# Will this change to a Trainium2 kernel pass its check?

The kernel runs 3 model parts in a row (dcn, ernie, nllbd) on the 8 cores of one Trainium2 chip. It is written with Tile and Bass and kept as a source tree under src/, which a build step joins into one file. The check builds it, runs it in the instruction-level simulator with the race detector on, and compares the outputs with a reference. The source before the change passes.

## The change

~~~diff
--- a/src/common/weave.py
+++ b/src/common/weave.py
@@ -3,7 +3,7 @@
         self.now = 0.0
     def until(self, when: float, share: float = 0.0):
         yield 0.0, max(0.0, when - self.now), share
-REST = 2.5
+REST = 1.7
 LEAST = 1.8
 class Fill:
     def __init__(self, clock: Clock, chain):
--- a/src/ernie/plan.py
+++ b/src/ernie/plan.py
@@ -48,8 +48,8 @@
         Slot("ernie.wk", (P, KD, P), BF16, "dcn.in", qkv),
         Slot("ernie.wv", (P, KD, P), BF16, "dcn.in", qkv),
         *(Slot(f"ernie.wo.{i}", (P, ALL_HEADS // 4, D), BF16, "dcn.c2" if i < 2 else "ernie.norm", "ernie.o.b") for i in range(4)),
-        Slot("ernie.wg", (P, KD, HIDDEN), BF16, "dcn.c2", "ernie.up.b"),
-        Slot("ernie.wu", (P, KD, HIDDEN), BF16, "dcn.c2", "ernie.up.b"),
+        Slot("ernie.wg", (P, KD, HIDDEN), BF16, "ernie.norm", "ernie.up.b"),
+        Slot("ernie.wu", (P, KD, HIDDEN), BF16, "ernie.norm", "ernie.up.b"),
         Slot("ernie.wd", (P, KH, D), BF16, "dcn.c2", last),
         Slot("ernie.cs", (P, 2, BLOCKS, 64), BF16, "dcn.in", "ernie.norm"),
         Slot("ernie.cs2", (P, 2, BLOCKS, 64, 2), BF16, "ernie.norm", "ernie.norm"),
--- a/src/plan.py
+++ b/src/plan.py
@@ -31,9 +31,9 @@
         *d["c0"], *d["cols"],
         *held("dcn.x", d["d1"][:1]), *d["d1"][1:], *d["c1"], *d["d2"], *d["d3"], *d["rows"], *d["c2"],
         *e["cols"], *e["rope"], *e["heads"], *n["vectors"][:1], *e["out"][:2],
-        *held("ernie.hT.a", e["out"][2:], n["vectors"][1:]),
-        *held("ernie.mix.a", e["up"]),
-        *held("ernie.h2T.a", e["down"], n["memory"], n["narrow"]),
+        *held("ernie.hT.a", e["out"][2:], e["up"]),
+        *held("ernie.mix.a", n["vectors"][1:], e["down"]),
+        *held("ernie.h2T.a", n["memory"], n["narrow"]),
         *held("nllbd.in", n["own"], n["mlp"][:1]),
         *held("nllbd.mix.own", n["cross"], n["mlp"][1:]),
     ]
--- a/src/schedule.py
+++ b/src/schedule.py
@@ -68,23 +68,23 @@
     yield from stage("ernie.qkv.a", qkv.run(kit, kit.ring(4, 4), A))
     yield from stage("ernie.attn.a", attention.attend(kit, A, kit.ring(4, 2), kit.ring(6, 1), kit.ring(7, 1)))
     y0.send(1)
+    for name in ("wg", "wu"):
+        scale_rows(kit, kit.sb(f"ernie.{name}"), 8, "ernie_g_m", kit.nc.scalar.mul)
     yield from landed("ernie.mix.in.a", 9.5)
     kit.net.window(8.0)
     yield from stage("ernie.o.a", oproj.run(kit, high, A))
     y0.send(2)
-    for name in ("wg", "wu"):
-        scale_rows(kit, kit.sb(f"ernie.{name}"), 8, "ernie_g_m", kit.nc.vector.tensor_scalar_mul)
     kit.vec.cast("nllbd.direct")
     yield from landed("ernie.h2T.all.a", 9.5)
     kit.net.window(12.0)
     yield from stage("ernie.up.a", mlp.up(kit, high, A))
     yield from stage("ernie.down.a", mlp.down(kit, high, A))
     y0.own()
-    yield from landed("ernie.part.in.a", 16.0)
+    yield from landed("ernie.part.in.a", 11.0)
     yield from stage("ernie.out.a", ernie_leave.run(kit, high, A))
     yield from stage("nllbd.in", nllbd_enter.run(kit))
     y0.send(2)
-    yield from landed("nllbd.in", 3.0)
+    yield from landed("nllbd.in", 5.0)
     kit.net.window(13.0)
     yield 0.0, 1.5
     yield from narrow.norm(kit, high, kit.sb("nllbd.in"), "a")
@@ -108,9 +108,9 @@
     y1.own()
     y1.finish()
     yield from landed("nllbd.hid.all", 6.0)
-    kit.net.window(99.0)
     yield from stage("nllbd.down", nllbd_mlp.down(kit, high))
     yield from stage("nllbd.out", nllbd_leave.send(kit))
+    kit.net.window(99.0)
     yield from landed("nllbd.last.all", 6.0)
     nllbd_leave.finish(kit)
 def filling_chain(kit):
~~~

## Review

The change alters REST in weave.py, the opening moments of ernie.wg and ernie.wu, the load order in src/plan.py, and, in src/schedule.py, the place and engine of one scale_rows loop, two landed shares and the place of one window call. How does the schedule read up to line 75?

~~~text
$ cat -n src/schedule.py | sed -n '1,75p'
1	from src import plan
2	from src.common import consts, exchange, outputs
3	from src.common.kit import Kit
4	from src.common.mm import scale_rows, warm
5	from src.common.vectors import Vectors
6	from src.common.weave import Fill, weave
7	from src.dcn import cross, deep, tail
8	from src.dcn import enter as dcn_enter
9	from src.ernie import attention, mlp, oproj, qkv, rope
10	from src.ernie import enter as ernie_enter
11	from src.ernie import leave as ernie_leave
12	from src.ernie.config import A, B
13	from src.nllbd import attend, memory, narrow, residual
14	from src.nllbd import enter as nllbd_enter
15	from src.nllbd import leave as nllbd_leave
16	from src.nllbd import mlp as nllbd_mlp
17	OUTPUTS = {"out0": 8, "out1.a": A.count} | {f"out1.b{j}": 1 for j in range(B.count)}
18	def run(tc, ins, outs) -> None:
19	    with tc.sbuf_pool(name="sbuf", bufs=1) as sbuf, tc.psum_pool(name="psum", bufs=1) as psum, tc.manual_schedule():
20	        kit = Kit(tc, ins, outs, sbuf, psum, plan.STAGES, plan.slots(), plan.loads())
21	        kit.vec = Vectors(kit, plan.GROUPS)
22	        landings = {name: kit.sb(name)[:] for name in plan.LANDINGS}
23	        landings |= {name: outputs.landing(kit, name, blocks) for name, blocks in OUTPUTS.items()}
24	        with exchange.opened(kit, landings) as kit.net:
25	            dcn(kit)
26	            kit.fill = Fill(kit.clock, filling_chain(kit))
27	            weave(kit.clock, long_chain(kit), kit.fill, lambda us: warm(kit, us), kit.end_long)
28	            print("CLOCK", [(n, round(t, 1)) for n, t in kit.log], "end", round(kit.clock.now, 1))
29	        kit.enter("end")
30	def dcn(kit) -> None:
31	    consts.make(kit)
32	    dcn_enter.load(kit)
33	    kit.enter("dcn.in")
34	    warm(kit, 5.0)
35	    dcn_enter.turned(kit, kit.ring(1, 4))
36	    warm(kit, 1.0)
37	    kit.vec.turn("dcn.cols", kit.ring(1, 1))
38	    kit.enter("dcn.c0")
39	    cross.run(kit, 0, kit.ring(0, 2))
40	    kit.enter("dcn.d1")
41	    deep.first(kit, kit.ring(2, 4))
42	    kit.enter("dcn.c1")
43	    cross.run(kit, 1, kit.ring(0, 2))
44	    kit.enter("dcn.d2")
45	    deep.second(kit, kit.ring(2, 2))
46	    kit.enter("dcn.d3")
47	    sums = deep.last(kit, kit.ring(4, 4))
48	    kit.enter("dcn.c2")
49	    tail.cross(kit, kit.ring(0, 4))
50	    tail.norm(kit)
51	    tail.finish(kit, sums)
52	def long_chain(kit):
53	    high, landed = kit.ring(6, 2), kit.net.landed
54	    y0 = outputs.Output(kit, "out0", 0, 0, OUTPUTS["out0"], kit.sb("dcn.y")[:])
55	    y1 = outputs.Output(kit, "out1.a", 1, A.cols.start, A.count, kit.sb("ernie.y.a")[:])
56	    def stage(name: str, chain):
57	        kit.enter(name)
58	        yield from chain
59	    yield from stage("ernie.norm", ernie_enter.run(kit, kit.ring(0, 4)))
60	    kit.vec.turn("ernie.cols", kit.ring(6, 1))
61	    for name in ("wk", "wq", "wv"):
62	        scale_rows(kit, kit.sb(f"ernie.{name}"), 8, "ernie_g_a", kit.nc.scalar.mul)
63	    rope.tables(kit, kit.ring(2, 2))
64	    kit.vec.turn("nllbd.turned", kit.ring(7, 1))
65	    yield 2.0, 0.0
66	    yield from landed("ernie.hT.all.a")
67	    kit.net.window(12.0)
68	    yield from stage("ernie.qkv.a", qkv.run(kit, kit.ring(4, 4), A))
69	    yield from stage("ernie.attn.a", attention.attend(kit, A, kit.ring(4, 2), kit.ring(6, 1), kit.ring(7, 1)))
70	    y0.send(1)
71	    yield from landed("ernie.mix.in.a", 9.5)
72	    kit.net.window(8.0)
73	    yield from stage("ernie.o.a", oproj.run(kit, high, A))
74	    y0.send(2)
75	    for name in ("wg", "wu"):
~~~

Old lines 75 on scaled wg and wu after oproj and y0.send(2); the change scales them before the wait on ernie.mix.in.a. What does the rest of the schedule do, with the filling chain and its order?

~~~text
$ cat -n src/schedule.py | sed -n '75,150p'
75	    for name in ("wg", "wu"):
76	        scale_rows(kit, kit.sb(f"ernie.{name}"), 8, "ernie_g_m", kit.nc.vector.tensor_scalar_mul)
77	    kit.vec.cast("nllbd.direct")
78	    yield from landed("ernie.h2T.all.a", 9.5)
79	    kit.net.window(12.0)
80	    yield from stage("ernie.up.a", mlp.up(kit, high, A))
81	    yield from stage("ernie.down.a", mlp.down(kit, high, A))
82	    y0.own()
83	    yield from landed("ernie.part.in.a", 16.0)
84	    yield from stage("ernie.out.a", ernie_leave.run(kit, high, A))
85	    yield from stage("nllbd.in", nllbd_enter.run(kit))
86	    y0.send(2)
87	    yield from landed("nllbd.in", 3.0)
88	    kit.net.window(13.0)
89	    yield 0.0, 1.5
90	    yield from narrow.norm(kit, high, kit.sb("nllbd.in"), "a")
91	    yield from stage("nllbd.qkv", narrow.qkv(kit, high))
92	    yield from stage("nllbd.attn", attend.own(kit, high))
93	    y0.send(2)
94	    yield from landed("nllbd.mix.own", 9.0)
95	    kit.net.window(18.0)
96	    yield from stage("nllbd.o", residual.run(kit, high, "o", kit.sb("nllbd.in")))
97	    yield from stage("nllbd.cq", narrow.norm(kit, high, kit.sb("nllbd.x"), "c"))
98	    yield from narrow.cross_q(kit, high)
99	    yield from stage("nllbd.cattn", attend.cross(kit, high))
100	    y0.send(1)
101	    y1.send(1)
102	    yield from landed("nllbd.mix.cross", 4.0)
103	    kit.net.window(14.0)
104	    yield from stage("nllbd.co", residual.run(kit, high, "co", kit.sb("nllbd.x")))
105	    yield from stage("nllbd.up", narrow.norm(kit, high, kit.sb("nllbd.x"), "m"))
106	    yield from nllbd_mlp.up(kit, high)
107	    y0.finish()
108	    y1.own()
109	    y1.finish()
110	    yield from landed("nllbd.hid.all", 6.0)
111	    kit.net.window(99.0)
112	    yield from stage("nllbd.down", nllbd_mlp.down(kit, high))
113	    yield from stage("nllbd.out", nllbd_leave.send(kit))
114	    yield from landed("nllbd.last.all", 6.0)
115	    nllbd_leave.finish(kit)
116	def filling_chain(kit):
117	    low, most, landed = kit.ring(0, 4), kit.ring(0, 5), kit.net.landed
118	    def stage(name: str, chain, light: bool = False):
119	        kit.fill.light = light
120	        yield 0.0, 0.0
121	        kit.enter(name)
122	        yield from chain
123	    yield from landed("ernie.hT.all.b")
124	    yield from stage("ernie.qkv.b", qkv.run(kit, low, B))
125	    yield from stage("ernie.attn.b", attention.attend(kit, B, kit.ring(0, 4), kit.ring(4, 1), kit.ring(5, 1)))
126	    yield from stage("nllbd.mem", memory.run(kit, low), light=True)
127	    yield from landed("ernie.mix.in.b")
128	    yield from stage("ernie.o.b", oproj.run(kit, most, B))
129	    kit.fill.light = True
130	    yield from landed("ernie.h2T.all.b")
131	    yield from stage("ernie.up.b", mlp.up(kit, most, B), light=True)
132	    yield from stage("ernie.down.b", mlp.down(kit, most, B), light=True)
133	    yield from landed("ernie.part.in.b")
134	    yield from stage("ernie.out.b", ernie_leave.run(kit, most, B))
135	    kit.enter("end.fill")
136	    last = [outputs.Output(kit, f"out1.b{j}", 1, B.cols.start + 128 * j, 1, kit.sb("ernie.y.b")[16 * j : 16 * j + 16, :]) for j in range(B.count)]
137	    for do in (outputs.Output.send, outputs.Output.own, outputs.Output.finish):
138	        for part in last:
139	            do(part)
~~~

The plan of stages and loads decides when wg and wu arrive. What are STAGES, the load list and the meaning of held in src/plan.py?

~~~text
$ cat -n src/plan.py | sed -n '1,70p'
1	from dataclasses import replace
2	from src.common import consts
3	from src.common.arena import Stage
4	from src.dcn import plan as dcn
5	from src.ernie import plan as ernie
6	from src.nllbd import plan as nllbd
7	LONG = [
8	    ("dcn.in", 0, 8), ("dcn.c0", 8, 13), ("dcn.d1", 12, 22), ("dcn.c1", 21, 27), ("dcn.d2", 26, 36),
9	    ("dcn.d3", 35, 40), ("dcn.c2", 39, 52), ("ernie.norm", 51, 63), ("ernie.qkv.a", 60, 69),
10	    ("ernie.attn.a", 66, 82), ("ernie.o.a", 79, 98), ("ernie.up.a", 96, 106), ("ernie.down.a", 103, 125),
11	    ("ernie.out.a", 122, 127), ("nllbd.in", 124, 138), ("nllbd.qkv", 135, 140), ("nllbd.attn", 137, 151),
12	    ("nllbd.o", 148, 156), ("nllbd.cq", 153, 162), ("nllbd.cattn", 159, 170), ("nllbd.co", 167, 175),
13	    ("nllbd.up", 172, 189), ("nllbd.down", 186, 191), ("nllbd.out", 188, 207), ("end", 204, 207),
14	]
15	FILL = [
16	    ("ernie.qkv.b", 69, 90), ("ernie.attn.b", 87, 120), ("nllbd.mem", 117, 143), ("ernie.o.b", 140, 162),
17	    ("ernie.up.b", 159, 185), ("ernie.down.b", 182, 203), ("ernie.out.b", 200, 207), ("end.fill", 204, 207),
18	]
19	STAGES = [Stage(*s) for s in LONG] + [Stage(*s, fills=True) for s in FILL]
20	FIRST, LAST = "dcn.in", "end"
21	GROUPS = [*dcn.GROUPS, *ernie.GROUPS, *nllbd.GROUPS]
22	LANDING = "dcn.in"
23	LANDINGS = [s.name for s in (*dcn.landings(LANDING), *ernie.landings(LANDING), *nllbd.landings(LANDING))]
24	def slots():
25	    shared = [*consts.slots(FIRST, LAST, "ernie.qkv.b"), *(slot for group in GROUPS for slot in group.slots())]
26	    return shared + dcn.slots() + dcn.landings(LANDING) + ernie.slots() + ernie.landings(LANDING) + nllbd.slots() + nllbd.landings(LANDING)
27	def loads():
28	    d, e, n = dcn.loads(), ernie.loads(), nllbd.loads()
29	    held = lambda event, *groups: [replace(load, after=event) for group in groups for load in group]
30	    return [
31	        *d["c0"], *d["cols"],
32	        *held("dcn.x", d["d1"][:1]), *d["d1"][1:], *d["c1"], *d["d2"], *d["d3"], *d["rows"], *d["c2"],
33	        *e["cols"], *e["rope"], *e["heads"], *n["vectors"][:1], *e["out"][:2],
34	        *held("ernie.hT.a", e["out"][2:], n["vectors"][1:]),
35	        *held("ernie.mix.a", e["up"]),
36	        *held("ernie.h2T.a", e["down"], n["memory"], n["narrow"]),
37	        *held("nllbd.in", n["own"], n["mlp"][:1]),
38	        *held("nllbd.mix.own", n["cross"], n["mlp"][1:]),
39	    ]
~~~

The shown lines give: the changed plan puts the up loads under event ernie.hT.a, the rest of vectors and down under ernie.mix.a, and memory and narrow under ernie.h2T.a. Which slots, GROUPS and loads does ernie/plan.py declare, and where is ernie_g_m?

~~~text
$ cat -n src/ernie/plan.py | sed -n '1,80p'
1	from src.common.arena import Slot
2	from src.common.dims import BF16, CORES, D, F32, HALF, KD, P
3	from src.common.stream import blocks
4	from src.common.vectors import Group
5	from src.ernie import rope
6	from src.ernie.config import A, ALL_HEADS, B, BLOCKS, HEADS, HIDDEN, MINE, TOKENS
7	GROUPS = [Group("ernie.cols", "turned", {"ernie_g_a": D, "ernie_g_m": D}, "dcn.in", "ernie.norm", "ernie.o.a")]
8	KH = HIDDEN // P
9	def chunk_slots(c) -> list[Slot]:
10	    at = lambda name: f"ernie.{name}.{c.name}"
11	    return [
12	        Slot(at("hT"), (P, KD, c.share), BF16, "ernie.norm", "ernie.norm"),
13	        Slot(at("raw"), (P, c.tokens), BF16, at("qkv"), at("qkv"), copies=3),
14	        Slot(at("rope"), (P, c.tokens), BF16, at("qkv"), at("qkv"), copies=4),
15	        Slot(at("vT"), (P, c.tokens), BF16, at("qkv"), at("qkv")),
16	        Slot(at("p"), (P, 1, TOKENS) if c.fills else (P, HEADS, c.tokens), BF16, at("attn"), at("attn"), copies=4 if c.fills else 2),
17	        Slot(at("pT"), (P, c.first + c.count, HEADS, P), BF16, at("attn"), at("attn"), copies=2),
18	        Slot(at("sm"), (P, 3, HEADS), F32, at("attn"), at("attn"), copies=4),
19	        Slot(at("mix"), (P, CORES, HEADS, c.share), BF16, at("attn"), at("attn")),
20	        Slot(at("x1T"), (P, KD, c.share), F32, at("o"), at("out")),
21	        Slot(at("sq"), (P, KD, c.share), BF16, at("o"), at("o")),
22	        Slot(at("ms"), (c.share, 1), F32, at("o"), at("o")),
23	        Slot(at("diag"), (c.share, c.share), F32, at("o"), at("o")),
24	        Slot(at("rstd"), (P, c.share), F32, at("o"), at("o")),
25	        Slot(at("h2T"), (P, KD, c.share), BF16, at("o"), at("o")),
26	        Slot(at("th"), (P, c.tokens), F32, at("up"), at("up"), copies=2),
27	        Slot(at("act"), (P, c.tokens), F32, at("up"), at("up"), copies=2),
28	        Slot(at("hidT"), (P, KH, c.tokens), BF16, at("up"), at("down")),
29	        Slot(at("part"), (P, CORES, KD, c.share), BF16, at("down"), at("down")),
30	        Slot(at("yT"), (P, KD, c.share), BF16, at("out"), at("out")),
31	        Slot(at("y"), (c.share, D), BF16, at("out"), "end" if c is A else "end.fill"),
32	    ]
33	def landings(born: str) -> list[Slot]:
34	    out = []
35	    for c in (A, B):
36	        at = lambda name: f"ernie.{name}.{c.name}"
37	        out += [
38	            Slot(at("hT.all"), (P, CORES, KD, c.share), BF16, born, at("qkv")),
39	            Slot(at("mix.in"), (P, CORES, HEADS, c.share), BF16, born, at("o")),
40	            Slot(at("h2T.all"), (P, CORES, KD, c.share), BF16, born, at("up")),
41	            Slot(at("part.in"), (P, CORES, KD, c.share), BF16, born, at("out")),
42	        ]
43	    return out
44	def slots() -> list[Slot]:
45	    qkv, attn, last = "ernie.qkv.b", "ernie.attn.b", "ernie.down.b"
46	    return chunk_slots(A) + chunk_slots(B) + [
47	        Slot("ernie.wq", (P, KD, HEADS * P), BF16, "dcn.in", qkv),
48	        Slot("ernie.wk", (P, KD, P), BF16, "dcn.in", qkv),
49	        Slot("ernie.wv", (P, KD, P), BF16, "dcn.in", qkv),
50	        *(Slot(f"ernie.wo.{i}", (P, ALL_HEADS // 4, D), BF16, "dcn.c2" if i < 2 else "ernie.norm", "ernie.o.b") for i in range(4)),
51	        Slot("ernie.wg", (P, KD, HIDDEN), BF16, "dcn.c2", "ernie.up.b"),
52	        Slot("ernie.wu", (P, KD, HIDDEN), BF16, "dcn.c2", "ernie.up.b"),
53	        Slot("ernie.wd", (P, KH, D), BF16, "dcn.c2", last),
54	        Slot("ernie.cs", (P, 2, BLOCKS, 64), BF16, "dcn.in", "ernie.norm"),
55	        Slot("ernie.cs2", (P, 2, BLOCKS, 64, 2), BF16, "ernie.norm", "ernie.norm"),
56	        Slot("ernie.cosT", (P, TOKENS), BF16, "ernie.norm", qkv),
57	        Slot("ernie.sinT", (P, TOKENS), BF16, "ernie.norm", qkv),
58	        Slot("ernie.y0T", (P, KD, MINE), BF16, "ernie.norm", "ernie.o.b"),
59	        Slot("ernie.junk", (P, HALF), BF16, "dcn.c2", "dcn.c2"),
60	        Slot("ernie.ss", (P, 2), F32, "dcn.c2", "ernie.norm"),
61	        Slot("ernie.diag", (P, MINE), F32, "ernie.norm", "ernie.norm"),
62	        Slot("ernie.rstd", (P, MINE), F32, "ernie.norm", "ernie.norm"),
63	        Slot("ernie.qT", (P, HEADS, TOKENS), BF16, "ernie.qkv.a", attn),
64	        Slot("ernie.kT", (P, TOKENS), BF16, "ernie.qkv.a", attn),
65	        Slot("ernie.v", (P, BLOCKS, P), BF16, "ernie.qkv.a", attn),
66	    ]
67	def loads():
68	    heads = [blocks("ernie.wq", "ernie_w_q", KD, 0, HEADS * P), blocks("ernie.wk", "ernie_w_k", KD, 0, P), blocks("ernie.wv", "ernie_w_v", KD, 0, P)]
69	    return {
70	        "cols": [g.load() for g in GROUPS],
71	        "rope": [rope.load()],
72	        "heads": heads,
73	        "out": [blocks(f"ernie.wo.{i}", "ernie_w_o", ALL_HEADS // 4, 0, D, row=i * 4 * P) for i in range(4)],
74	        "up": [blocks("ernie.wg", "ernie_w_gate", KD, 0, HIDDEN), blocks("ernie.wu", "ernie_w_up", KD, 0, HIDDEN)],
75	        "down": [blocks("ernie.wd", "ernie_w_down", KH, 0, D)],
76	    }
~~~

Hazards so far: placement overlap of wg and wu from ernie.norm, a load queued before its slot is born, a scalar queue block at scale_rows, and window or landed counts. The arena module is imported by src/plan.py line 3. How does arena.py place slots?

~~~text
$ cat -n src/common/arena.py | sed -n '1,80p'
1	from dataclasses import dataclass
2	from src.common.dims import BANK, BANKS, P, size_of
3	ALIGN = 32
4	MARGIN = 10.0
5	OVERLAP = 4.0
6	@dataclass(frozen=True)
7	class Stage:
8	    name: str
9	    start: float
10	    end: float
11	    fills: bool = False
12	@dataclass(frozen=True)
13	class Slot:
14	    name: str
15	    shape: tuple
16	    dtype: object
17	    born: str
18	    dies: str
19	    copies: int = 1
20	    @property
21	    def stride(self) -> int:
22	        n = size_of(self.dtype)
23	        for d in self.shape[1:]:
24	            n *= d
25	        return -(-n // ALIGN) * ALIGN
26	    @property
27	    def nbytes(self) -> int:
28	        return self.stride * self.copies
29	def place(slots: list[Slot], stages: list[Stage]) -> tuple[dict[str, int], int]:
30	    at = {s.name: (i, s) for i, s in enumerate(stages)}
31	    life = {}
32	    for s in slots:
33	        (a, born), (b, dies) = at[s.born], at[s.dies]
34	        assert s.name not in life and born.start <= dies.end, s.name
35	        life[s.name] = (a, born, b, dies)
36	    def before(x, y) -> bool:
37	        (_, _, end, dies), (start, born, _, _) = x, y
38	        if dies.fills == born.fills:
39	            return end < start and dies.end <= born.start + OVERLAP
40	        return dies.end + MARGIN <= born.start
41	    def apart(x, y) -> bool:
42	        return before(x, y) or before(y, x)
43	    done: list[tuple[int, int, tuple]] = []
44	    offsets = {}
45	    for slot in sorted(slots, key=lambda s: (-s.nbytes, life[s.name][0], life[s.name][2])):
46	        mine = life[slot.name]
47	        busy = sorted((lo, hi) for lo, hi, other in done if not apart(mine, other))
48	        start = 0
49	        for lo, hi in busy:
50	            if start + slot.nbytes <= lo:
51	                break
52	            start = max(start, hi)
53	        offsets[slot.name] = start
54	        done.append((start, start + slot.nbytes, mine))
55	    return offsets, max(hi for _, hi, _ in done)
56	class Ring:
57	    def __init__(self, arena: "Arena", first: int, count: int):
58	        assert first + count <= BANKS
59	        self.arena, self.first, self.count, self.turn = arena, first, count, 0
60	    def next(self, shape, dtype, name: str = "ps"):
61	        nbytes = size_of(dtype)
62	        for d in shape[1:]:
63	            nbytes *= d
64	        wide = -(-nbytes // BANK)
65	        if self.turn % self.count + wide > self.count:
66	            self.turn = 0
67	        bank = self.first + self.turn % self.count
68	        self.turn = (self.turn + wide) % self.count
69	        return self.arena.bank(bank, shape, dtype, name)
70	class Arena:
71	    def __init__(self, sbuf, psum, slots: list[Slot], stages: list[Stage], limit: int):
72	        self.sbuf, self.psum = sbuf, psum
73	        self.slots = {s.name: s for s in slots}
74	        self.offsets, self.total = place(slots, stages)
75	        assert self.total <= limit, f"the plan takes {self.total} bytes of a partition, {limit} are there"
76	        self.tiles: dict[tuple[str, int], object] = {}
77	    def sb(self, name: str, copy: int = 0):
78	        slot = self.slots[name]
79	        copy %= slot.copies
80	        if (name, copy) not in self.tiles:
~~~

In stream.py, when is a held load issued, on which queue, and does an unborn slot at the head hold back those behind it?

~~~text
$ cat -n src/common/stream.py | sed -n '1,70p'
1	from dataclasses import dataclass
2	from concourse import mybir
3	from src.common.dims import spans
4	RING = 12
5	PACKET = 1 << 18
6	@dataclass(frozen=True)
7	class Load:
8	    slot: str
9	    parts: tuple
10	    after: str = ""
11	class Stream:
12	    def __init__(self, kit, loads: list[Load]):
13	        self.kit, self.waiting, self.count = kit, list(loads), 0
14	        self.sems = [kit.tc.alloc_semaphore(f"stream{i}") for i in range(RING)]
15	        self.seen: dict[str, object] = {}
16	    def pump(self) -> None:
17	        kit = self.kit
18	        while self.waiting:
19	            load = self.waiting[0]
20	            if not kit.born(load.slot) or (load.after and load.after not in self.seen):
21	                return
22	            self.waiting.pop(0)
23	            self.issue(load)
24	    def issue(self, load: Load) -> None:
25	        kit, tile, sem = self.kit, self.kit.sb(load.slot), self.sems[self.count % RING]
26	        self.count += 1
27	        parts = [(part(tile), source(kit)) for part, source in load.parts]
28	        parts = [piece for out, src in parts for piece in packets(out, src)]
29	        with kit.tc.tile_critical(name=load.slot.replace(".", "_"), done={(sem, 16 * len(parts)): [tile]}):
30	            for out, src in parts:
31	                kit.nc.sync.dma_start(out=out, in_=src).then_inc(sem, 16)
32	            section = kit.tc.active_crit_inst
33	        if load.after and self.seen[load.after]:
34	            sync = mybir.DependencyInfo(mybir.DependencyClass.Sync, mybir.DependencyReason.DATA)
35	            kit.tc.add_manual_dep(section, self.seen[load.after], sync, reason="load held back for an exchange")
36	    def event(self, name: str, inst=None) -> None:
37	        self.seen[name] = inst.ins.name if inst is not None else ""
38	        self.pump()
39	def packets(out, src) -> list:
40	    if out.shape[0] != 128 or len(out.shape) < 3:
41	        return [(out, src)]
42	    step = max(1, PACKET * out.shape[1] // out.nbytes())
43	    return [(out[:, a : a + n], src[:, a : a + n]) for a, n in spans(out.shape[1], step)]
44	def whole(slot: str, source, after: str = "") -> Load:
45	    return Load(slot, ((lambda tile: tile[:], source),), after)
46	def blocks(slot: str, name: str, k_tiles: int, first: int, width: int, row: int = 0) -> Load:
47	    def source(kit):
48	        rows = kit.ins[name][row : row + k_tiles * 128, first : first + width]
49	        return rows.rearrange("(k p) n -> p k n", p=128)
50	    return whole(slot, source)
51	def runs(slot: str, name: str) -> Load:
52	    return whole(slot, lambda kit: kit.ins[name].rearrange("(p k) n -> p k n", p=128))
~~~

place in arena.py separates slots by stage index and declared times with OVERLAP within one chain, and by declared times plus MARGIN across chains; Stream.pump issues loads in strict list order on nc.sync. The change cuts one landed share from 16.0 to 11.0, raises another from 3.0 to 5.0 and moves a window call after nllbd_leave.send. Where in src are landed and window defined, and where are window and event used?

~~~text
$ grep -rnE 'window|def landed|\.event\(|born\(' src
src/ernie/mlp.py:12:            landed = (lambda inst: kit.event(f"ernie.h2T.{c.name}", inst)) if m == i == 0 else None
src/ernie/qkv.py:16:        landed = (lambda inst: kit.event(f"ernie.hT.{c.name}", inst)) if i == 0 else None
src/ernie/oproj.py:12:        landed = (lambda inst: kit.event(f"ernie.mix.{c.name}", inst)) if n == 0 else None
src/nllbd/enter.py:7:    kit.event("nllbd.in", bn(kit, kit.sb("nllbd.in"), TOKENS, "nllbd", 0))
src/nllbd/residual.py:14:            kit.event("nllbd.mix.own", first)
src/schedule.py:67:    kit.net.window(12.0)
src/schedule.py:72:    kit.net.window(8.0)
src/schedule.py:79:    kit.net.window(12.0)
src/schedule.py:88:    kit.net.window(13.0)
src/schedule.py:95:    kit.net.window(18.0)
src/schedule.py:103:    kit.net.window(14.0)
src/schedule.py:111:    kit.net.window(99.0)
src/dcn/enter.py:12:    kit.event("dcn.x", last)
src/common/kit.py:32:    def born(self, slot: str) -> bool:
src/common/kit.py:35:        self.stream.event(name, inst)
src/common/stream.py:20:            if not kit.born(load.slot) or (load.after and load.after not in self.seen):
src/common/exchange.py:22:        self.rings_free, self.window_end = 0.0, 0.0
src/common/exchange.py:24:    def window(self, microseconds: float) -> None:
src/common/exchange.py:25:        self.window_end = self.kit.clock.now + microseconds
src/common/exchange.py:29:        return self.kit.long_done or start + self.landings[name].nbytes() / RATE < self.window_end
src/common/exchange.py:49:    def landed(self, name: str, share: float = 0.0):
~~~

The grep placed window and landed in src/common/exchange.py lines 22 to 49. How do they choose the moment of sending, and which semaphores do the exchanges count on?

~~~text
$ cat -n src/common/exchange.py | sed -n '1,80p'
1	from contextlib import contextmanager
2	from concourse import mybir
3	from concourse.libnrt import get_dma_mask_from_physical
4	from concourse.replica_groups import PhysicalAddress, logical_to_physical_core_id
5	from src.common.dims import CORES, GROUPS
6	POOL = mybir.EngineType.Pool
7	FIXED, RATE = 3.0, 0.15e6
8	ALL_ENGINES = 16
9	def address(arm, rank: int):
10	    logical = arm.logical - arm.logical % CORES + rank
11	    return PhysicalAddress.from_phys(logical_to_physical_core_id(logical, arm.node_id_4), node_id=arm.node_id_4)
12	def target(arm, rank: int) -> dict:
13	    pa = address(arm, rank)
14	    return {"pid": pa.pnc, "routing_id": pa.rid, "dma_engine_mask": get_dma_mask_from_physical(arm.pa.phys, pa.phys)}
15	def incoming(arm, rank: int) -> int:
16	    return get_dma_mask_from_physical(address(arm, rank).phys, arm.pa.phys).bit_count()
17	class Exchange:
18	    def __init__(self, kit, cc, landings: dict):
19	        self.kit, self.cc, self.landings = kit, cc, landings
20	        self.sem = dict(zip(landings, cc.sems, strict=True))
21	        self.arrival: dict[str, float] = {}
22	        self.rings_free, self.window_end = 0.0, 0.0
23	        self.deferred: list = []
24	    def window(self, microseconds: float) -> None:
25	        self.window_end = self.kit.clock.now + microseconds
26	        self._send_deferred()
27	    def _fits(self, name: str) -> bool:
28	        start = max(self.kit.clock.now, self.rings_free)
29	        return self.kit.long_done or start + self.landings[name].nbytes() / RATE < self.window_end
30	    def _send_deferred(self) -> None:
31	        while self.deferred and self._fits(self.deferred[0][0]):
32	            name, src, form = self.deferred.pop(0)
33	            self._broadcast(name, src, False, **form)
34	    def _broadcast(self, name: str, src, fill: bool, **form) -> None:
35	        if fill:
36	            self.deferred.append((name, src, form))
37	            self._send_deferred()
38	            return
39	        out, sem = self.landings[name], self.sem[name]
40	        inc = self.cc.remote_dma_broadcast_einops(out, src, remote_sem=sem, **form)
41	        self.cc.wait_inc(sem, inc, acquire=[out])
42	        start = max(self.kit.clock.now, self.rings_free)
43	        self.rings_free = start + out.nbytes() / RATE
44	        self.arrival[name] = self.rings_free + FIXED
45	    def gather(self, name: str, src, pattern: str, sizes=None, fill: bool = False) -> None:
46	        self._broadcast(name, src, fill, repeat=pattern, sizes=sizes)
47	    def scatter(self, name: str, src, pattern: str, sizes=None, fill: bool = False) -> None:
48	        self._broadcast(name, src, fill, rearrange=pattern, sizes=sizes)
49	    def landed(self, name: str, share: float = 0.0):
50	        while name not in self.arrival:
51	            self._send_deferred()
52	            assert name in self.arrival or not self.kit.long_done, f"{name} is never sent"
53	            if name not in self.arrival:
54	                yield 0.0, 1.0, 0.0
55	        yield from self.kit.clock.until(self.arrival[name], share)
56	    def swap_pairs(self, name: str, pieces: list) -> None:
57	        out, sem = self.landings[name], self.sem[name]
58	        for arm in self.kit.tc.SwitchCoreId([POOL]):
59	            for piece, src in pieces:
60	                self.cc.remote_dma(piece(out), src, remote_sem=sem, **target(arm, arm.logical % CORES ^ 1))
61	        self.cc.wait_inc(sem, ALL_ENGINES * len(pieces), acquire=[out])
62	    def to_first(self, name: str, piece, src) -> None:
63	        out, sem = self.landings[name], self.sem[name]
64	        for arm in self.kit.tc.SwitchCoreId([POOL]):
65	            rank = arm.logical % CORES
66	            if rank:
67	                self.cc.remote_dma(piece(out, rank), src, remote_sem=sem, **target(arm, 0))
68	        self.rings_free = max(self.kit.clock.now, self.rings_free) + (CORES - 1) * src.nbytes() / RATE
69	    def end_first(self, name: str, pieces: int) -> None:
70	        out, sem = self.landings[name], self.sem[name]
71	        for arm in self.kit.tc.SwitchCoreId([POOL]):
72	            if arm.logical % CORES == 0:
73	                self.cc.wait_inc(sem, pieces * sum(incoming(arm, r) for r in range(1, CORES)), acquire=[out])
74	@contextmanager
75	def opened(kit, landings: dict):
76	    with kit.tc.collective(replica_groups=GROUPS, shared_outs=list(landings.values()), sems=len(landings)) as cc:
77	        yield Exchange(kit, cc, landings)
~~~

The REST constant lies in src/common/weave.py and falls from 2.5 to 1.7, below LEAST at 1.8. How does weave use REST, LEAST and share to interleave the two chains?

~~~text
$ cat -n src/common/weave.py | sed -n '1,80p'
1	class Clock:
2	    def __init__(self):
3	        self.now = 0.0
4	    def until(self, when: float, share: float = 0.0):
5	        yield 0.0, max(0.0, when - self.now), share
6	REST = 2.5
7	LEAST = 1.8
8	class Fill:
9	    def __init__(self, clock: Clock, chain):
10	        self.clock, self.chain, self.light, self.ready = clock, chain, False, 0.0
11	    def spend(self, budget: float, end: float, only_light: bool) -> None:
12	        while budget > 0.0 and self.ready < max(end, self.clock.now + 0.1) and not (only_light and not self.light):
13	            self.clock.now = max(self.clock.now, self.ready)
14	            unit = next(self.chain, None)
15	            if unit is None:
16	                return
17	            busy, gap, *network = unit
18	            if network:
19	                self.ready = self.clock.now + gap
20	            else:
21	                budget -= busy + gap
22	                self.clock.now += busy + gap
23	def weave(clock: Clock, long, fill: Fill, warm, at_end) -> None:
24	    for busy, gap, *share in long:
25	        clock.now += busy
26	        end = clock.now + gap
27	        if share:
28	            fill.spend(share[0], end, False)
29	        elif gap >= LEAST:
30	            fill.spend(gap, end, True)
31	        warm(end - clock.now - REST)
32	        clock.now = max(clock.now, end)
33	    at_end()
34	    fill.spend(1e9, 1e9, False)
~~~

The order of loads changes between wg and wu and the nllbd vectors after the first; for wd only the hold changes, from ernie.h2T.a to ernie.mix.a. Which loads, slots and lives does nllbd/plan.py declare?

~~~text
$ cat -n src/nllbd/plan.py | sed -n '1,80p'
1	from src.common.arena import Slot
2	from src.common.dims import BF16, CORES, D, F32, KD, P
3	from src.common.stream import blocks, runs, whole
4	from src.common.vectors import Group
5	from src.nllbd.config import ALL_HIDDEN, HEADS, HIDDEN, MEM_BLOCKS, MEMORY, TOKENS
6	GROUPS = [
7	    Group("nllbd.turned", "turned", {f"nllbd_b_{n}": P for n in ("q", "k", "cq", "ck")}, "dcn.in", "ernie.norm", "nllbd.cq"),
8	    Group(
9	        "nllbd.direct", "direct", {**{f"nllbd_{v}_{n}": D for n in "acm" for v in "gb"}, "nllbd_b_up": HIDDEN}, "ernie.qkv.a", "ernie.up.a", "nllbd.up"
10	    ),
11	    Group("nllbd.rows", "row", {"nllbd_b_cv": P, "nllbd_b_v": P, "nllbd_b_o": D, "nllbd_b_co": D, "nllbd_b_down": P}, "ernie.qkv.a", "", "nllbd.down"),
12	]
13	KH = HIDDEN // P
14	def slots() -> list[Slot]:
15	    narrow = {"wq": "qkv", "wk": "qkv", "wv": "qkv", "wcq": "cq", "wck": "mem", "wcv": "mem"}
16	    return [Slot(f"nllbd.{n}", (P, KD, P), BF16, "ernie.o.a" if last != "mem" else "ernie.up.a", f"nllbd.{last}") for n, last in narrow.items()] + [
17	        Slot("nllbd.wo", (P, KD, D), BF16, "nllbd.in", "nllbd.o"),
18	        Slot("nllbd.wco", (P, KD, D), BF16, "nllbd.o", "nllbd.co"),
19	        Slot("nllbd.wup", (P, KD, HIDDEN), BF16, "nllbd.in", "nllbd.up"),
20	        Slot("nllbd.wd", (P, CORES, KH, P), BF16, "nllbd.o", "nllbd.down"),
21	        Slot("nllbd.mem", (P, MEM_BLOCKS, D), BF16, "ernie.up.a", "nllbd.mem"),
22	        Slot("nllbd.memT", (P, KD, MEMORY), BF16, "nllbd.mem", "nllbd.mem"),
23	        Slot("nllbd.ckT", (P, MEMORY), BF16, "nllbd.mem", "nllbd.cattn"),
24	        Slot("nllbd.cv", (P, MEM_BLOCKS, P), BF16, "nllbd.mem", "nllbd.cattn"),
25	        Slot("nllbd.x", (TOKENS, D), F32, "nllbd.o", "nllbd.out"),
26	        Slot("nllbd.stat", (TOKENS, 2, 6), F32, "nllbd.in", "nllbd.up"),
27	        Slot("nllbd.mv", (TOKENS, 2), F32, "nllbd.in", "nllbd.up"),
28	        Slot("nllbd.rstd", (TOKENS, 1), F32, "nllbd.in", "nllbd.up"),
29	        Slot("nllbd.h", (TOKENS, D), BF16, "nllbd.in", "nllbd.up"),
30	        Slot("nllbd.hT", (P, KD, TOKENS), BF16, "nllbd.in", "nllbd.up"),
31	        Slot("nllbd.qT", (P, TOKENS), BF16, "nllbd.qkv", "nllbd.cattn"),
32	        Slot("nllbd.kT", (P, TOKENS), BF16, "nllbd.qkv", "nllbd.attn"),
33	        Slot("nllbd.v", (TOKENS, P), BF16, "nllbd.qkv", "nllbd.attn"),
34	        Slot("nllbd.p", (TOKENS, HEADS, MEMORY), BF16, "nllbd.attn", "nllbd.cattn"),
35	        Slot("nllbd.pT", (P, HEADS, MEM_BLOCKS, TOKENS), BF16, "nllbd.attn", "nllbd.cattn"),
36	        Slot("nllbd.sm", (TOKENS, 3, HEADS), F32, "nllbd.attn", "nllbd.cattn"),
37	        Slot("nllbd.mix", (P, TOKENS), BF16, "nllbd.attn", "nllbd.cattn"),
38	        Slot("nllbd.hidT", (P, KH, TOKENS), BF16, "nllbd.up", "nllbd.up"),
39	        Slot("nllbd.last", (TOKENS, P), BF16, "nllbd.down", "nllbd.out"),
40	        Slot("nllbd.y", (TOKENS, D), BF16, "nllbd.out", "nllbd.out"),
41	    ]
42	def landings(born: str) -> list[Slot]:
43	    return [
44	        Slot("nllbd.in", (P, D), BF16, born, "nllbd.o"),
45	        Slot("nllbd.mix.own", (P, CORES, TOKENS), BF16, born, "nllbd.o"),
46	        Slot("nllbd.mix.cross", (P, CORES, TOKENS), BF16, born, "nllbd.co"),
47	        Slot("nllbd.hid.all", (P, CORES, KH, TOKENS), BF16, born, "nllbd.down"),
48	        Slot("nllbd.last.all", (TOKENS, CORES, P), BF16, born, "nllbd.out"),
49	    ]
50	def loads():
51	    wd = lambda kit: kit.ins["nllbd_w_down"].rearrange("(r p c) n -> p r c n", p=P, c=KH)
52	    mem = lambda kit: kit.ins["nllbd_mem"].rearrange("(b p) d -> p b d", p=P)
53	    assert ALL_HIDDEN == CORES * HIDDEN
54	    memory = [runs("nllbd.wck", "nllbd_w_ck"), runs("nllbd.wcv", "nllbd_w_cv"), whole("nllbd.mem", mem)]
55	    narrow = [runs(f"nllbd.w{n}", f"nllbd_w_{n}") for n in ("q", "k", "v", "cq")]
56	    return {
57	        "vectors": [g.load() for g in GROUPS],
58	        "memory": memory,
59	        "narrow": narrow,
60	        "own": [blocks("nllbd.wo", "nllbd_w_o", KD, 0, D)],
61	        "cross": [blocks("nllbd.wco", "nllbd_w_co", KD, 0, D)],
62	        "mlp": [runs("nllbd.wup", "nllbd_w_up"), whole("nllbd.wd", wd)],
63	    }
~~~

The schedule takes scale_rows and warm from mm.py. What does each do, and does warm take the clock or a shared PSUM bank, now that REST is smaller?

~~~text
$ cat -n src/common/mm.py | sed -n '1,60p'
1	from src.common.dims import F32, HALF, P
2	CYCLE = 1 / 1950
3	LEAST = 0.026
4	WARM_BANK = 5
5	def busy(count: int, columns: int) -> float:
6	    return count * max(LEAST, columns * CYCLE)
7	def accumulate(nc, out, pairs, first: bool = True, last: bool = True):
8	    done, pairs = [], list(pairs)
9	    for i, (lhsT, rhs) in enumerate(pairs):
10	        done.append(nc.tensor.matmul(out, lhsT=lhsT, rhs=rhs, start=first and i == 0, stop=last and i == len(pairs) - 1))
11	    return done[0]
12	def in_units(nc, out, pairs, columns: int, unit: float = 0.9, started=None):
13	    pairs = list(pairs)
14	    step = max(1, round(unit / busy(1, columns)))
15	    for a in range(0, len(pairs), step):
16	        part = pairs[a : a + step]
17	        first = accumulate(nc, out, part, a == 0, a + step >= len(pairs))
18	        if started and a == 0:
19	            started(first)
20	        yield busy(len(part), columns), 0.0
21	def turn(kit, ps, src, rows: int) -> None:
22	    kit.nc.tensor.transpose(out=ps, in_=src, identity=kit.sb("ident")[:rows, :rows])
23	def channel_major(kit, ring, weight, k_tiles: int, n_tiles: int, rhs, tokens: int, evict, per_bank: int = 0) -> None:
24	    per_bank = per_bank or max(1, HALF // tokens)
25	    for n0 in range(0, n_tiles, per_bank):
26	        ps = ring.next((P, per_bank, tokens), F32)
27	        for n in range(n0, min(n0 + per_bank, n_tiles)):
28	            accumulate(kit.nc, ps[:, n - n0, :], [(weight(k, n), rhs(k)) for k in range(k_tiles)])
29	        for n in range(n0, min(n0 + per_bank, n_tiles)):
30	            evict(n, ps[:, n - n0, :])
31	def token_major(kit, ps, lhsT, k_tiles: int, weight, rows=()):
32	    nc, ones = kit.nc, kit.sb("ones")
33	    tokens = ps.shape[0]
34	    pairs = [(ones[:1, :tokens], row) for row in rows] + [(lhsT(k), weight(k)) for k in range(k_tiles)]
35	    return accumulate(nc, ps, pairs)
36	def scale_rows(kit, weight, k_tiles: int, gain: str, multiply) -> None:
37	    for k in range(k_tiles):
38	        multiply(weight[:, k, :], weight[:, k, :], kit.vec.col(gain, k))
39	def warm(kit, microseconds: float) -> None:
40	    some, n = kit.sb("warm"), 256
41	    count = int(microseconds / busy(1, n))
42	    if count > 0:
43	        ps = kit.arena.bank(WARM_BANK, (P, n), F32, "ps_warm")
44	        accumulate(kit.nc, ps[:], [(some[:, :P], some[:])] * count)
~~~

mm.py shows warm writing PSUM bank 5 (WARM_BANK) without advancing the clock, so a smaller REST emits warming after gaps that had none. Which yields in src have which gaps?

~~~text
$ grep -rnE 'yield [0-9(b][^f]*, [0-9.]+$|Slot\("(warm|ones|ident|mask)|^(D|P|KD|HALF|OWN|WHO|MINE|CORES|TOKENS|BLOCKS|BANK|BANKS|KO)\b.*=|^D, |^CORES, ' src
src/ernie/config.py:2:BLOCKS = 6
src/ernie/config.py:4:MINE = BLOCKS * SHARE
src/ernie/config.py:5:TOKENS = 128 * BLOCKS
src/ernie/mlp.py:19:    yield 0.0, 1.5
src/ernie/mlp.py:31:        yield busy(KH * per_bank, c.tokens), 0.0
src/ernie/leave.py:9:    yield 0.0, 0.8
src/ernie/leave.py:17:    yield busy(KD, P), 0.0
src/ernie/enter.py:18:    yield busy(8, P), 1.0
src/ernie/attention.py:54:            yield busy(to_mix + 1, 2 * P), 0.0
src/ernie/attention.py:57:    yield 0.0, 0.4
src/ernie/attention.py:60:    yield busy(to_mix + 1, 2 * P), 0.0
src/ernie/qkv.py:26:    yield busy(6, c.tokens), 0.3
src/ernie/qkv.py:31:    yield busy(c.count, P), 0.5
src/ernie/oproj.py:15:    yield 0.0, 1.2
src/ernie/oproj.py:19:    yield 0.3, 1.2
src/nllbd/config.py:1:TOKENS = 96
src/nllbd/narrow.py:9:    yield 0.0, 3.8
src/nllbd/narrow.py:22:    yield busy(3 * KD, P), 0.0
src/nllbd/narrow.py:25:    yield busy(KD, TOKENS), 0.5
src/nllbd/mlp.py:12:    yield busy(KD * KH, TOKENS), 0.0
src/nllbd/mlp.py:18:    yield busy(1 + CORES * KH, P), 0.0
src/nllbd/leave.py:4:    yield 0.0, 0.0
src/nllbd/enter.py:9:    yield 0.0, 0.0
src/nllbd/memory.py:13:        yield busy(KD, P), 0.0
src/nllbd/memory.py:17:    yield busy(KD, MEMORY), 0.0
src/nllbd/memory.py:23:    yield busy(MEM_BLOCKS * (KD + 1), P), 0.0
src/nllbd/attend.py:16:    yield busy(2, width), 2.6
src/nllbd/attend.py:22:    yield busy(2 * len(sizes), TOKENS), 0.6
src/nllbd/attend.py:29:    yield busy(2 * len(sizes), TOKENS), 0.0
src/nllbd/residual.py:15:        yield busy(KD + 1, HALF), 0.0
src/schedule.py:65:    yield 2.0, 0.0
src/schedule.py:89:    yield 0.0, 1.5
src/schedule.py:120:        yield 0.0, 0.0
src/dcn/config.py:1:TOKENS = 128
src/dcn/config.py:3:BLOCKS = 8
src/dcn/config.py:5:OWN = 512
src/dcn/config.py:6:WHO = 2
src/dcn/plan.py:7:KO, KH = OWN // P, HIDDEN // P
src/common/mm.py:20:        yield busy(len(part), columns), 0.0
src/common/dims.py:2:P = 128
(55 lines in all)
~~~

qkv.run yields gaps of 0.3 and 0.5 at lines 26 and 31, too short for REST; attend.py line 16 in nllbd yields 2.6. The memory total stays open. Does the check accept the changed kernel?

## Verdict

1. The change opens ernie.wg and ernie.wu later, loads them on ernie.hT.a, scales them on nc.scalar before oproj, shifts fill budget, lowers REST and moves window(99.0).
2. Memory: place (arena.py 36-48) separates c2-dying tiles by stage index and 52 <= 51+4. The lives of wg and wu shrink; the first-fit total was not computed, so out of memory stays open, likely small.
3. Loads: stream.py 18-23 pops in order; qkv.py 16 fires before line 69's attention, so the loads precede scaling. ernie_g_m lives to ernie.o.a (ernie/plan.py 7). vectors[1:] fire at oproj.py 12, before cast.
4. warm writes bank 5. Newly warmed gap 2.6 (attend.py 16, high = ring(6, 2)) is off it; qkv.py gaps are 0.3 and 0.5, too short.
5. Weightiest: fill delay. place lets a slot born in nllbd.qkv take bytes of one that dies in attn.b (120 + 10 <= 135), and mem must finish before nllbd.cattn. Budgets 16+3 become 11+5; mem stays light, and mix.own gives 9 more. Likely both finish in time.
6. window(99.0) now comes before the wait on nllbd.last.all; Pool order likely stays alike on all cores.
7. Outcome: likely passes.

Forecast: passes.

## The check

~~~text
tile_stack_dcn_ernie_nllbd.py: 40 modules, 1482 lines
Relative error of output 0 in the simulator: 3.303e-03
Relative error of output 1 in the simulator: 4.630e-03
Relative error of output 2 in the simulator: 5.717e-03
1 passed
~~~

## What the pass rests on

The changed kernel passed with all three errors below 6e-3; the memory total held. Safety rests on wg and wu loads being emitted before scale_rows.

~~~text
$ grep -rnE 'never written|before it is written|unwritten|uninitialized|not been written|read before|no writer|without a write' docs/trainium-docs/programming-models/02-tile.md
(nothing)
~~~

A build-time refusal and a simulator message are different failures. What does the library hold for a read of unwritten tile memory?

~~~text
$ grep -rnE 'uninitiali[sz]ed|never written|read before (it|any|being)|potentially conflicting' lib/concourse
(library or docs, not printed)
~~~

The docs page showed no match; the library grep showed that the simulator has a check_uninitialized_reads setting, on by default in timeline_sim.py and bass_interp_rust.pyi. If the up loads wait for ernie.mix.a again, does the early scaling read unloaded bytes?

The hold on ernie.hT.a makes Stream.pump emit the loads of ernie.wg and ernie.wu during qkv.a, before scale_rows of the changed schedule. Held on ernie.mix.a instead, they are emitted in oproj, after that scaling. The nc.scalar.mul of scale_rows then reads wg with no load of it written ahead. The simulator's check of reads should report bytes that were never written through ernie_wg_0, or that another tile left there.

~~~diff
--- a/src/plan.py
+++ b/src/plan.py
@@ -31,8 +31,8 @@
         *d["c0"], *d["cols"],
         *held("dcn.x", d["d1"][:1]), *d["d1"][1:], *d["c1"], *d["d2"], *d["d3"], *d["rows"], *d["c2"],
         *e["cols"], *e["rope"], *e["heads"], *n["vectors"][:1], *e["out"][:2],
-        *held("ernie.hT.a", e["out"][2:], e["up"]),
-        *held("ernie.mix.a", n["vectors"][1:], e["down"]),
+        *held("ernie.hT.a", e["out"][2:]),
+        *held("ernie.mix.a", e["up"], n["vectors"][1:], e["down"]),
         *held("ernie.h2T.a", n["memory"], n["narrow"]),
         *held("nllbd.in", n["own"], n["mlp"][:1]),
         *held("nllbd.mix.own", n["cross"], n["mlp"][1:]),
~~~

Bad read: the run should stop at the scalar multiplication of scale_rows in mm.py line 38 on ernie_wg_0, reported as uninitialized or potentially conflicting with an earlier tile; likely no deadlock at the build.

~~~text
tile_stack_dcn_ernie_nllbd.py: 40 modules, 1482 lines
E   concourse.bass_interp.WorkerFailure: Worker process crashed during simulation: 1 (exit code 1), 2 (exit code 1), 3 (exit code 1), 4 (exit code 1), 5 (exit code 1), 6 (exit code 1), 7 (exit code 1), 8 (exit code 1)
E   Worker 1 raised RuntimeError: Attempt to read data for sbuf tensor ernie_wg_0_4476 (id: 102) accessed memory that's potentially conflicting with
E     - dcn_h1T_other_0_107 (debug: Some(OpDebugInfo(OpDebugInfoData { op_name: None, tensorizer_id: None, filename: Some("tile_stack_dcn_ernie_nllbd.py"), lineno: Some(105), bass_funcname: Some("common_arena__Arena.sb"), kernel_name: Some("test_tile_stack_dcn_ernie_nllbd:timed_kernel"), 
E    [len(self.mem_ids) = 183]
E   caused by RuntimeError: in instruction I-4477: OpDebugInfo(OpDebugInfoData { op_name: None, tensorizer_id: None, filename: Some("tile_stack_dcn_ernie_nllbd.py"), lineno: Some(275), bass_funcname: Some("common_mm__scale_rows"), kernel_name: Some("test_tile_stack_dcn_ernie_nllbd:timed_kernel"), 
E   (The other workers' errors are in this exception's `raised`, and on stderr.)
1 failed
~~~

## Why

In the changed kernel the loads of ernie.wg and ernie.wu are held on ernie.hT.a, an event that qkv.py line 16 sets up for i == 0. Stream.pump therefore emits both loads during ernie.qkv.a, ahead of their moved scaling, which follows ernie.attn.a. The try put the two loads back on ernie.mix.a, set up in oproj.py line 12, behind that scaling. All eight workers then raised, and worker 1 named a read of ernie_wg_0 in scale_rows, potentially conflicting with dcn_h1T_other_0. This bears out the load order; the runs do not isolate REST, the fill budgets, the moved window(99.0), the engine of the scaling or the later birth of the two slots. In these versions, the kernel held where the loads of wg and wu were emitted before their scaling, and failed where that scaling came first.

Read before the verdict: src/schedule.py:1-75, src/schedule.py:75-150, src/plan.py:1-70, src/ernie/plan.py:1-80, src/common/arena.py:1-80, src/common/stream.py:1-70, src/common/exchange.py:1-80, src/common/weave.py:1-80, src/nllbd/plan.py:1-80, src/common/mm.py:1-60.
